# Will this change to a Trainium2 kernel pass its check?

The kernel runs 3 model parts in a row (nemotron, olmoe, olmo) on the 8 cores of one Trainium2 chip. It is written with Tile and Bass and kept as a source tree under src/, which a build step joins into one file. The check builds it, runs it in the instruction-level simulator with the race detector on, and compares the outputs with a reference. The source before the change passes.

## The change

~~~diff
--- a/src/olmoe/overflow.py
+++ b/src/olmoe/overflow.py
@@ -20,7 +20,7 @@
         nc.vector.tensor_copy(out=L.over[:], in_=total[:])
     norm_table(nc)
 def above_capacity(L, e):
-    return L.nc.values_load(L.top_count[0:1, e : e + 1], min_val=0, max_val=T) > CAP
+    return L.nc.values_load(L.top_count[0:1, e : e + 1], min_val=0, max_val=T) > 8
 def tokens_without_slot(L):
     nc, tile, big = L.nc, L.sb.over.tile, L.sb.over_weights.tile
     hT = tile([128, KT, T], BF16, "over_hT")
@@ -30,7 +30,7 @@
     inverse_rms(nc, rstd[:], L.x2[:], tile([T, D], BF16, "over_junk")[:], L.eps)
     gate, own = big([T, XC], F32, "over_gate"), slice(XC * TEAM, None)
     nc.vector.scalar_tensor_tensor(
-        out=gate[:], in0=L.slot[:, own], scalar=float(CAP), in1=L.gates[:, own], op0=ALU.is_ge, op1=ALU.mult
+        out=gate[:], in0=L.slot[:, own], scalar=8.0, in1=L.gates[:, own], op0=ALU.is_ge, op1=ALU.mult
     )
     times(nc, gate[:], gate[:], rstd[:])
     return hT, gate, rstd
--- a/src/olmoe/prepare.py
+++ b/src/olmoe/prepare.py
@@ -29,6 +29,7 @@
     nc.gpsimd.iota(
         L.iota[:], pattern=[[1, CAP]], base=0, channel_multiplier=0, allow_small_or_imprecise_dtypes=True
     )
+    nc.gpsimd.memset(L.iota[:, 8:], 1000.0)
     L.causal = const([128, 128], F32, "causal")
     fill_causal(nc, L.causal, [[-1, 128]], NEG)
     L.rowsel = const([128, TR, STEP], BF16, "rowsel")
~~~

## Review

The diff lowers the capacity threshold in src/olmoe/overflow.py from CAP to 8 and overwrites part of L.iota in src/olmoe/prepare.py. This read of overflow.py, the first file of the diff, asks what above_capacity and tokens_without_slot guard, and which tiles, collectives and branches stand behind them.

~~~text
$ cat -n src/olmoe/overflow.py | sed -n '1,75p'
1	from src.common.activations import gated, norm_table, silu
2	from src.common.base import ALU, BF16, F32
3	from src.common.norms import inverse_rms, times
4	from src.common.pe import accumulate, by_dve, in_banks, times_gain, transposed
5	from src.common.stream import rows_of
6	from src.olmoe.config import CAP, D, DT, F, KT, T, TEAM, XC
7	from src.olmoe.experts import feature_columns
8	def overflow(L):
9	    nc = L.nc
10	    L.over = L.sb.const.tile([T, DT], BF16, "over")
11	    nc.gpsimd.memset(L.over[:], 0.0)
12	    with L.tc.If(above_capacity(L, XC)):
13	        hT, gate, rstd = tokens_without_slot(L)
14	        total = L.sb.over_weights.tile([T, DT], F32, "over_total")
15	        nc.gpsimd.memset(total[:], 0.0)
16	        tiles = room(L)
17	        for e in range(XC):
18	            with L.tc.If(above_capacity(L, e)):
19	                one_expert(L, e, hT, gate, rstd, total, tiles)
20	        nc.vector.tensor_copy(out=L.over[:], in_=total[:])
21	    norm_table(nc)
22	def above_capacity(L, e):
23	    return L.nc.values_load(L.top_count[0:1, e : e + 1], min_val=0, max_val=T) > CAP
24	def tokens_without_slot(L):
25	    nc, tile, big = L.nc, L.sb.over.tile, L.sb.over_weights.tile
26	    hT = tile([128, KT, T], BF16, "over_hT")
27	    columns = lambda ps, k: accumulate(nc, ps, [(feature_columns(L, k), L.c.ident[:])])
28	    in_banks(L, "over", hT[:], 4, columns, F32, times_gain(L, L.gm, 4))
29	    rstd = big([T, 1], F32, "over_rstd")
30	    inverse_rms(nc, rstd[:], L.x2[:], tile([T, D], BF16, "over_junk")[:], L.eps)
31	    gate, own = big([T, XC], F32, "over_gate"), slice(XC * TEAM, None)
32	    nc.vector.scalar_tensor_tensor(
33	        out=gate[:], in0=L.slot[:, own], scalar=float(CAP), in1=L.gates[:, own], op0=ALU.is_ge, op1=ALU.mult
34	    )
35	    times(nc, gate[:], gate[:], rstd[:])
36	    return hT, gate, rstd
37	def room(L):
38	    tile, big = L.sb.over.tile, L.sb.over_weights.tile
39	    w_down = [big([128, 4, F], BF16, f"over_w{r}") for r in range(TEAM)]
40	    team = big([128, TEAM, 4 * T], BF16, "over_team")
41	    return w_down, team, tile([T, F], F32, "over_act"), tile([T, F], BF16, "over_hid"), big([128, 4, T], BF16, "over_hidT")
42	def one_expert(L, e, hT, gate, rstd, total, tiles):
43	    nc, (w_down, team, act, hid, hidT) = L.nc, tiles
44	    for r, w in enumerate(w_down):
45	        nc.sync.dma_start(out=w[:], in_=rows_of(L.ins["w_down"][XC * r + e], 4))
46	    with L.xchg.block("over", [team], 1):
47	        pair = []
48	        for name in ("w_gate", "w_up"):
49	            ps = L.ps("over", [T, F])
50	            accumulate(nc, ps[:], ((hT[:, 8 * c + j], L.w[name, e, c][j]) for c in range(2) for j in range(8)))
51	            pair.append(ps)
52	        silu(nc, act[:], pair[0][:], scale=rstd[:])
53	        gated(nc, hid[:], pair[1][:], act[:], scale=gate[:, e : e + 1])
54	        in_banks(L, "over", hidT[:], 4, transposed(L, [hid[:, i::4] for i in range(4)]), BF16, by_dve(L))
55	        src = hidT[:].rearrange("p k t -> p (k t)")
56	        nc.scalar.copy(out=L.own.place_in_team(team, 1, TEAM), in_=src.unsqueeze(1))
57	        L.xchg.to_team(team, src, TEAM)
58	    ps = L.ps("over_out", [T, DT])
59	    accumulate(nc, ps[:], ((team[:, r, i * T : (i + 1) * T], w_down[r][:, i]) for r in range(TEAM) for i in range(4)))
60	    nc.vector.tensor_tensor(out=total[:], in0=total[:], in1=ps[:], op=ALU.add)
~~~

Lines 8-20 nest the exchange of one_expert inside data-dependent branches on L.top_count, and line 33 keeps gates for slots at or above the threshold. This grep, from those names and L.iota in the diff, asks where top_count, iota, slot, CAP and overflow are set and read across src.

~~~text
$ grep -rnE 'top_count|iota|\.slot\b|\bCAP\b|overflow|L\.over\b|sb\.over|"over|\.If\(' src
src/schedule.py:30:from src.olmoe.overflow import overflow
src/schedule.py:71:    enter("e.overflow")
src/schedule.py:72:    overflow(e)
src/common/stages.py:11:    "e.overflow",
src/common/collect.py:13:        sem, own = self.slot(), self.slot() if local else None
src/common/collect.py:32:        sems = [self.slot() for _ in groups]
src/common/collect.py:48:        sem = self.slot()
src/common/exchange.py:28:        sem = self.slot()
src/olmoe/down.py:3:from src.olmoe.config import CAP, DT, T, TEAM, XC, XT
src/olmoe/down.py:9:    add_to(L, ps_y, L.c.ident[:], L.over)
src/olmoe/down.py:29:    rows, dn = slice(0, CAP * (XC - 1)), dns[r % 2]
src/olmoe/down.py:38:    nc, s, tile = L.nc, slice(CAP * (XC - 1), CAP * XC), L.sb.last.tile
src/olmoe/down.py:53:    s = slice(CAP * x, CAP * (x + 1))
src/olmoe/down.py:55:        ps[s, :], lhsT=L.hid_all[:, r, 128 * i + CAP * x : 128 * i + CAP * (x + 1)],
src/olmoe/experts.py:6:from src.olmoe.config import CAP, D, DT, F, T, TEAM, XC
src/olmoe/experts.py:28:    L.hT = [L.sb.late.tile([128, 4, XC * CAP], BF16, f"hT{n}") for n in range(4)]
src/olmoe/experts.py:52:            s, split = slice(CAP * e, CAP * (e + 1)), n == 1 and e == XC - 1
src/olmoe/experts.py:66:    most, last = slice(0, CAP * (XC - 1)), slice(CAP * (XC - 1), CAP * XC)
src/olmoe/routing.py:4:from src.olmoe.config import CAP, T, TEAM, X, XC, XT
src/olmoe/routing.py:20:    slot = L.slot = const([T, n], F32, "slot")
src/olmoe/routing.py:23:    take = L.take_all = work([T, n, CAP], BF16, "take")
src/olmoe/routing.py:25:        out=take[:], in0=bcast_mid(slot[:], CAP), in1=bcast_lead(L.iota[:], n), op=ALU.is_equal
src/olmoe/routing.py:27:    L.take = const([T, XC * CAP], BF16, "take_own")
src/olmoe/routing.py:28:    L.take_f = const([T, XC * CAP], F32, "take_f")
src/olmoe/routing.py:46:    L.top_count = L.sb.const.tile([1, XC + 1], mybir.dt.int32, "top_count")
src/olmoe/routing.py:48:    nc.vector.tensor_reduce(out=L.top_count[:, 0:XC], in_=by_place, axis=AXIS.X, op=ALU.max)
src/olmoe/routing.py:49:    nc.vector.tensor_reduce(out=L.top_count[:, XC:], in_=count[:], axis=AXIS.X, op=ALU.max)
src/olmoe/routing.py:60:        p = slice(e * CAP, (e + 1) * CAP)
src/olmoe/config.py:14:CAP = 32
src/olmoe/overflow.py:6:from src.olmoe.config import CAP, D, DT, F, KT, T, TEAM, XC
src/olmoe/overflow.py:8:def overflow(L):
src/olmoe/overflow.py:10:    L.over = L.sb.const.tile([T, DT], BF16, "over")
src/olmoe/overflow.py:11:    nc.gpsimd.memset(L.over[:], 0.0)
src/olmoe/overflow.py:12:    with L.tc.If(above_capacity(L, XC)):
src/olmoe/overflow.py:14:        total = L.sb.over_weights.tile([T, DT], F32, "over_total")
src/olmoe/overflow.py:18:            with L.tc.If(above_capacity(L, e)):
src/olmoe/overflow.py:20:        nc.vector.tensor_copy(out=L.over[:], in_=total[:])
src/olmoe/overflow.py:23:    return L.nc.values_load(L.top_count[0:1, e : e + 1], min_val=0, max_val=T) > CAP
src/olmoe/overflow.py:25:    nc, tile, big = L.nc, L.sb.over.tile, L.sb.over_weights.tile
src/olmoe/overflow.py:26:    hT = tile([128, KT, T], BF16, "over_hT")
(60 lines in all)
~~~

The grep showed CAP = 32 in src/olmoe/config.py line 14, iota compared with slot in src/olmoe/routing.py line 25, and top_count reduced at lines 46-49. This read of routing.py asks how slot is numbered, whether the selection stays complementary to gate, and whether top_count is equal on every core.

~~~text
$ cat -n src/olmoe/routing.py | sed -n '1,75p'
1	from concourse import mybir
2	from src.common.base import ALU, AXIS, BF16, F32, bcast_lead, bcast_mid
3	from src.common.pe import by_dve, in_banks, spread_rows, transposed
4	from src.olmoe.config import CAP, T, TEAM, X, XC, XT
5	def spread_gates(L):
6	    nc = L.nc
7	    ps = L.ps("gates", [T, X])
8	    spread_rows(nc, ps[:], L.rows["gates"][:].rearrange("a (j x) -> a j x", j=8), L.spread)
9	    every = L.sb.work.tile([T, X], F32, "gates_all")
10	    nc.vector.tensor_copy(out=every[:], in_=ps[:])
11	    L.gates = L.sb.const.tile([T, XT + XC], F32, "gates")
12	    nc.scalar.copy(out=L.gates[:, 0:XT], in_=L.own.part_of_team(every, XT, TEAM))
13	    nc.scalar.copy(out=L.gates[:, XT:], in_=L.own.part(every, XC))
14	def assign_slots(L):
15	    nc, n, work, const = L.nc, XT + XC, L.sb.work.tile, L.sb.const.tile
16	    mask = work([T, n], BF16, "mask")
17	    nc.vector.tensor_scalar(out=mask[:], in0=L.gates[:], scalar1=0.0, scalar2=None, op0=ALU.not_equal)
18	    ps = L.ps("slot", [T, n])
19	    nc.tensor.matmul(ps[:], lhsT=L.before[:], rhs=mask[:], start=True, stop=True)
20	    slot = L.slot = const([T, n], F32, "slot")
21	    nc.vector.scalar_tensor_tensor(out=slot[:], in0=ps[:], scalar=1.0, in1=mask[:], op0=ALU.add, op1=ALU.mult)
22	    nc.vector.tensor_scalar(out=slot[:], in0=slot[:], scalar1=-1.0, scalar2=None, op0=ALU.add)
23	    take = L.take_all = work([T, n, CAP], BF16, "take")
24	    nc.vector.tensor_tensor(
25	        out=take[:], in0=bcast_mid(slot[:], CAP), in1=bcast_lead(L.iota[:], n), op=ALU.is_equal
26	    )
27	    L.take = const([T, XC * CAP], BF16, "take_own")
28	    L.take_f = const([T, XC * CAP], F32, "take_f")
29	    for out in (L.take, L.take_f):
30	        nc.vector.tensor_copy(out=out[:], in_=take[:, XT:].rearrange("p x s -> p (x s)"))
31	def slots_on_partitions(L):
32	    L.put = L.sb.const.tile([128, TEAM, T], BF16, "put")
33	    flat = L.take_all[:].rearrange("p x s -> p (x s)")
34	    blocks = [flat[:, r * 128 : (r + 1) * 128] for r in range(TEAM)]
35	    in_banks(L, "put", L.put[:], TEAM, transposed(L, blocks), BF16, by_dve(L))
36	def count_tokens(L):
37	    nc, gates, work = L.nc, L.rows["gates"], L.sb.work.tile
38	    mask = work([16, 8 * X], BF16, "count_mask")
39	    nc.vector.tensor_scalar(out=mask[:], in0=gates[:], scalar1=0.0, scalar2=None, op0=ALU.not_equal)
40	    ps = L.ps("count", [1, 8 * X])
41	    nc.tensor.matmul(ps[:], lhsT=L.c.ones[0:16, 0:1], rhs=mask[:], start=True, stop=True)
42	    count = work([1, X], F32, "count")
43	    nc.vector.tensor_reduce(
44	        out=count[:], in_=ps[:].rearrange("o (j x) -> o x j", j=8), axis=AXIS.X, op=ALU.add
45	    )
46	    L.top_count = L.sb.const.tile([1, XC + 1], mybir.dt.int32, "top_count")
47	    by_place = count[:].rearrange("o (r e) -> o e r", e=XC)
48	    nc.vector.tensor_reduce(out=L.top_count[:, 0:XC], in_=by_place, axis=AXIS.X, op=ALU.max)
49	    nc.vector.tensor_reduce(out=L.top_count[:, XC:], in_=count[:], axis=AXIS.X, op=ALU.max)
50	def slot_scales(L):
51	    nc, const = L.nc, L.sb.const.tile
52	    cols = const([T, XC + 1], F32, "slot_cols")
53	    nc.vector.tensor_copy(out=cols[:, 0:XC], in_=L.gates[:, XT:])
54	    nc.vector.tensor_copy(out=cols[:, XC : XC + 1], in_=L.rstd2[:])
55	    ps = L.ps("scales", [128, XC + 1])
56	    nc.tensor.matmul(ps[:], lhsT=L.take_f[:], rhs=cols[:], start=True, stop=True)
57	    L.r_slot, L.gr_slot = (const([128, 1], F32, name) for name in ("r_slot", "gr_slot"))
58	    nc.vector.tensor_copy(out=L.r_slot[:], in_=ps[:, XC : XC + 1])
59	    for e in range(XC):
60	        p = slice(e * CAP, (e + 1) * CAP)
61	        nc.vector.tensor_tensor(out=L.gr_slot[p], in0=ps[p, e : e + 1], in1=L.r_slot[p], op=ALU.mult)
~~~

Lines 21-25 number slots from 0, with -1 for unchosen tokens, so iota above 7 would match none at 1000; lines 47-49 take maxima over all experts' counts, while equality of rows["gates"] between cores was not shown. Following L.xchg.block at overflow.py line 46: how does src/common/exchange.py order team writes?

~~~text
$ cat -n src/common/exchange.py | sed -n '1,70p'
1	from contextlib import contextmanager
2	from src.common.base import GROUPS, N_CORES
3	from src.common.collect import PointToPoint
4	from src.common.order import let_go
5	SLOTS = "R p f -> S p R f"
6	STACK = "R a f -> S (R a) f"
7	SLICES = "R p S f -> S p R f"
8	COLUMNS = "R p (S f) -> S p R f"
9	TOKEN_ROWS = "R (S a) f -> S (R a) f"
10	class Exchange(PointToPoint):
11	    def __init__(self, tc):
12	        self.tc, self.nc = tc, tc.nc
13	        self.cc, self.slots = None, []
14	        self.sends = {}
15	        self.landed = []
16	    @contextmanager
17	    def block(self, name, outs, transfers):
18	        with self.tc.collective(
19	            replica_groups=GROUPS, sems=transfers, shared_outs=[t[:] for t in outs], stream=name
20	        ) as self.cc:
21	            self.slots, self.landed = list(self.cc.sems), list(outs)
22	            yield self
23	        assert not self.slots, f"{name}: {len(self.slots)} semaphores too many"
24	        self.cc = None
25	    def slot(self):
26	        return self.slots.pop(0)
27	    def _broadcast(self, dst, src, **pattern):
28	        sem = self.slot()
29	        inc = self.cc.remote_dma_broadcast_einops(dst, src, remote_sem=sem, **pattern)
30	        self.sends.setdefault(dst.tensor.name, []).append(self.cc.last_trigger)
31	        return self.cc.wait_inc(sem, inc, acquire=[dst])
32	    def gather(self, dst, src, pattern=SLOTS):
33	        return self._broadcast(dst, src, repeat=pattern)
34	    def scatter(self, dst, src, pattern=SLICES):
35	        return self._broadcast(dst, src, rearrange=pattern)
36	    def hand_on(self, x, rows, src):
37	        columns = x[rows].rearrange("t (g r f) -> t g r f", g=src.shape[1], r=N_CORES)
38	        return self.gather(columns, src, "R p g f -> S p g R f")
39	    def received(self, inst, tile):
40	        for send in self.sent(tile):
41	            let_go(self.tc, inst, send, "the receive semaphore covers the send to oneself")
42	        return inst
43	    def reader(self, tile):
44	        return lambda inst: self.received(inst, tile)
45	    def sent(self, tile):
46	        return self.sends[tile[:].tensor.name]
47	    def settle(self, sources):
48	        for tile in sources:
49	            self.nc.gpsimd.memset(tile[0:1, 0:1], 0.0)
~~~

The preceding printed lines showed one_expert calling L.xchg.block and L.xchg.to_team inside the branches at overflow.py lines 46 and 57, and the grep showed self.slot() in src/common/collect.py. What does src/common/collect.py do for to_team, and which semaphores and waits does it use?

~~~text
$ cat -n src/common/collect.py | sed -n '1,70p'
1	import concourse.bass as bass
2	from src.common.base import N_CORES
3	from src.common.routes import PORTS, arms, engines_between, port_rows, route_to
4	def _dst(arm, rank, ap, sem):
5	    pid, rid, _ = route_to(arm, rank)
6	    return bass.Dst(ap, rid=rid, pnc=pid, write_sem=sem.sem)
7	def _ports_by_engine(reach):
8	    for engine in range(PORTS):
9	        if reach >> engine & 1:
10	            yield engine, (engine,) if reach == 0xFFFF else (engine, engine ^ 4)
11	class PointToPoint:
12	    def collect(self, pieces, whole, engines=0xFFFF, in_place=False, local=False):
13	        sem, own = self.slot(), self.slot() if local else None
14	        masks = [engines_between(r, 0) & engines for r in range(N_CORES)]
15	        if in_place:
16	            masks[0] = 0
17	        for arm, rank in arms(self.tc):
18	            pid, rid, _ = route_to(arm, 0)
19	            for place, src in pieces if masks[rank] else ():
20	                self.cc.remote_dma(
21	                    place(rank), src, remote_sem=sem, local_sem=own, pid=pid, routing_id=rid,
22	                    dma_engine_mask=masks[rank],
23	                )
24	            if rank == 0:
25	                self.cc.wait_inc(sem, len(pieces) * sum(m.bit_count() for m in masks), acquire=[whole])
26	            if local and masks[rank]:
27	                self.cc.wait_inc(
28	                    own, len(pieces) * masks[rank].bit_count(), acquire_for_writing=[src for _, src in pieces],
29	                    block_collective=True,
30	                )
31	    def collect_by_ports(self, place, src, groups):
32	        sems = [self.slot() for _ in groups]
33	        for arm, rank in arms(self.tc):
34	            for sem, ranks in zip(sems, groups):
35	                if rank and rank in ranks:
36	                    self._send_by_ports(arm, 0, place(rank), src, sem)
37	                elif not rank:
38	                    total = sum(engines_between(r, 0).bit_count() for r in ranks)
39	                    self.cc.wait_inc(sem, total, acquire=[place(r)[:] for r in ranks])
40	    def _send_by_ports(self, arm, rank, out, in_, sem):
41	        transfers = []
42	        for engine, ports in _ports_by_engine(route_to(arm, rank)[2]):
43	            rows = [p for port in ports for p in port_rows(port)]
44	            pieces = [([in_[p]], [_dst(arm, rank, out[p], sem)]) for p in rows]
45	            transfers.append(bass.RemoteDMATransfer(dma_engine_mask=1 << engine, pieces=pieces))
46	        self.cc.remote_dma_fused(transfers)
47	    def to_team(self, out, src, size, spared=4):
48	        sem = self.slot()
49	        for arm, rank in arms(self.tc):
50	            me, pieces = rank % size, [[] for _ in range(PORTS)]
51	            for port in range(PORTS):
52	                for n in range(1, size):
53	                    m = (n + me) % size
54	                    for h, p in enumerate(port_rows(port)):
55	                        engine = port if port >= spared else port + 2 * spared + spared * h
56	                        pieces[engine].append(([src[p]], [_dst(arm, rank - me + m, out[p, me], sem)]))
57	            self.cc.remote_dma_fused(
58	                [bass.RemoteDMATransfer(dma_engine_mask=1 << e, pieces=pieces[e]) for e in range(spared, PORTS)]
59	            )
60	            self.cc.wait_inc(sem, (PORTS - spared) * (size - 1), acquire=[out[:]])
~~~

exchange.py lines 18-22 open tc.collective with shared_outs, and collect.py lines 47-60 make peers write into team and wait on one semaphore. Hazards: a fast peer overwriting team before the e-1 matmul has read it, and semaphore reuse. Where does lib define collective, shared_outs and wait_inc?

~~~text
$ grep -rnE 'def collective\b|shared_outs|def wait_inc|block_collective|stream_barrier|def If\b|acquire_for_writing' lib/concourse
(library or docs, not printed)
~~~

The grep pointed to lib/concourse/tile.py lines 607-746 for the collective's contract and waits. Two hazards follow from overflow.py lines 53-57: hidT refilled before the earlier send has read it, and team overwritten early. What does the contract say about peers' readiness and send sources?

~~~text
$ cat -n lib/concourse/tile.py | sed -n '598,677p'
(library or docs, not printed)
~~~

The preceding read of tile.py lines 604-657 did not show where the stated slots and buffers are shared at run time. From overflow.py lines 39-41 and 50: which pools hold over and over_weights, where is L.w made and released, and who else opens streams?

~~~text
$ grep -rnE 'over_weights|sb\.(late|last|over)\b|"(late|last|over)"|L\.w\b|L\.w\[|\.block\(|iota|e\.over|pool\(|"over\b|over=' src
src/nemotron/down.py:18:    banks, w = [L.ps("down") for _ in range(4)], L.w["w_down", g]
src/nemotron/project.py:13:    with L.xchg.block("x2", (*L.x2_all, L.part), NO + 1):
src/nemotron/project.py:23:        pairs = ((w[:, n * 128 : (n + 1) * 128], L.mix_all[h][:, r, :]) for r, w in enumerate(L.w["w_o"][h]))
src/nemotron/up.py:34:            ps[:, c0 + lo : c0 + hi], lhsT=L.w["w_up"][n, r][:, f * 128 : (f + 1) * 128], rhs=L.h2[:, n, r, lo:hi],
src/nemotron/loads.py:29:            L.w.setdefault(name, []).extend(slices)
src/nemotron/loads.py:33:    loads, L.w["w_o"] = zip(*(cut(L.sb.w_o, f"wo{h}", wo[h], [N_CORES]) for h in range(HEADS)))
src/nemotron/loads.py:42:    L.w["w_up"] |= {(n, r): one for r, one in zip(range(lo, hi), slices)}
src/nemotron/loads.py:46:    loads, L.w["w_down", g] = cut(L.sb.w_down, f"wd{g}", wd[:, :, g * 1024 : (g + 1) * 1024], [3] * (FF_T // 3))
src/nemotron/loads.py:50:    L.w, L.wd_tiles = {"w_up": {}}, {}
src/nemotron/attend.py:27:    with L.xchg.block("mix", L.mix_all, HEADS):
src/nemotron/qkv.py:14:        project(L, L.kk, L.w["w_k"][j], j, start=j == 0)
src/nemotron/qkv.py:19:        project(L, L.zv, L.w["w_v"][j], j, part=part, start=j == 0)
src/nemotron/qkv.py:22:    w = lambda h, j: L.w["w_q"][j][:, h * 128 : (h + 1) * 128]
src/schedule.py:30:from src.olmoe.overflow import overflow
src/schedule.py:58:    with n.xchg.block("sum", (*n_down.make_room(n), e.x), n_down.TRANSFERS + n_finish.TRANSFERS):
src/schedule.py:64:    with e.xchg.block("rows", e_attend.make_room(e), e_attend.TRANSFERS):
src/schedule.py:71:    enter("e.overflow")
src/schedule.py:75:    with e.xchg.block("hidden", (*e_finish.make_room(e), o.x_halves), e_finish.TRANSFERS):
src/schedule.py:89:    with o.xchg.block("olmo", o_qkv.make_room(o), o_finish.TRANSFERS):
src/common/stages.py:11:    "e.overflow",
src/common/arena.py:75:    with tc.tile_pool(name="sbuf", bufs=1) as sbuf, tc.psum_pool(name="psum", bufs=1) as psum:
src/olmoe/down.py:6:    nc, late = L.nc, L.sb.late.tile
src/olmoe/down.py:32:        add_to(L, ps_y, by_token[:, i], L.w["w_down"][XT - 1][i])
src/olmoe/down.py:38:    nc, s, tile = L.nc, slice(CAP * (XC - 1), CAP * XC), L.sb.last.tile
src/olmoe/down.py:56:        rhs=L.w["w_down"][XC * r + x][i], start=(i == 0), stop=(i == 3),
src/olmoe/experts.py:14:    L.ps_last = [L.ps("last", [128, F // 2]) for _ in range(2)]
src/olmoe/experts.py:28:    L.hT = [L.sb.late.tile([128, 4, XC * CAP], BF16, f"hT{n}") for n in range(4)]
src/olmoe/experts.py:43:    L.x2_cols = L.sb.late.tile([T, DT], BF16, "x2_cols")
src/olmoe/experts.py:58:                lhsT=L.hT[2 * c + j // 4][:, j % 4, s], rhs=L.w[name, e, c][j][:, cols],
src/olmoe/experts.py:62:    nc, tile = L.nc, L.sb.late.tile
src/olmoe/routing.py:25:        out=take[:], in0=bcast_mid(slot[:], CAP), in1=bcast_lead(L.iota[:], n), op=ALU.is_equal
src/olmoe/overflow.py:10:    L.over = L.sb.const.tile([T, DT], BF16, "over")
src/olmoe/overflow.py:14:        total = L.sb.over_weights.tile([T, DT], F32, "over_total")
src/olmoe/overflow.py:25:    nc, tile, big = L.nc, L.sb.over.tile, L.sb.over_weights.tile
src/olmoe/overflow.py:28:    in_banks(L, "over", hT[:], 4, columns, F32, times_gain(L, L.gm, 4))
src/olmoe/overflow.py:38:    tile, big = L.sb.over.tile, L.sb.over_weights.tile
src/olmoe/overflow.py:46:    with L.xchg.block("over", [team], 1):
src/olmoe/overflow.py:49:            ps = L.ps("over", [T, F])
src/olmoe/overflow.py:50:            accumulate(nc, ps[:], ((hT[:, 8 * c + j], L.w[name, e, c][j]) for c in range(2) for j in range(8)))
src/olmoe/overflow.py:54:        in_banks(L, "over", hidT[:], 4, transposed(L, [hid[:, i::4] for i in range(4)]), BF16, by_dve(L))
(72 lines in all)
~~~

The src grep showed one stream named "over" reopened per e, while pool placement stayed unshown. New hazard: to_team reaches only team ranks, so a core could open the next "over" barrier early. Where does lib define barrier semaphores?

~~~text
$ grep -rnE 'alternate_barrier_sems|barrier_sems?\b.*(collective|ready|peer|wait)|def (_?ready_signal|_?barrier|_emit_ready|signal_ready)' lib/concourse
(library or docs, not printed)
~~~

The grep pointed to lib/concourse/tile.py, with barrier waits at lines 1207-1215 and the key functions at 1861-2065. Following those keys: what does the function after line 2059 emit, and can a core's second ready increment meet a slower core's first wait?

~~~text
$ cat -n lib/concourse/tile.py | sed -n '2066,2145p'
(library or docs, not printed)
~~~

Those lines count and allocate kept semaphores and ring slots; they did not show the ready barrier's counting. The open hazard remains the "over" barrier set reused per e while to_team carries no arrival from another team. What do the docs say about consecutive collectives whose data does not come from every member?

~~~text
$ grep -rnE '(ready signal|ready|barrier).*(every|all|each|member|peer|next|previous|overtak|stream|subset|lap)|alternate_barrier|subset of|every (member|peer|core).*(send|receiv)' docs
(library or docs, not printed)
~~~

The docs lines did not show what happens when consecutive collectives move data only within teams; collectives.md line 380 wants a handshake that includes the peer ahead of a remote DMA into it. The earlier grep pointed to tile.py lines 1857-1917. Do those lines show whether one "over" barrier set counts several peers together, or guards against a second ready signal?

~~~text
$ cat -n lib/concourse/tile.py | sed -n '1850,1929p'
(library or docs, not printed)
~~~

Lines 1861-1892 of tile.py showed, for a collective without entry and without alternate_barrier_sems, one barrier set per stream and replica groups, with as many semaphores as steps, but not the step sizes. That hazard stays open. Does the check report a semaphore race once several experts pass through the "over" block?

## Verdict

1. The change lowers the overflow threshold from 32 (config.py line 14) to 8 and masks iota from 8 on. Slots start at 0 (routing.py lines 21-25), so taken slots 0-7 and gate's is_ge 8 are complementary; 1000 likely matches nothing.
2. The branches at overflow.py lines 12 and 18 now likely run for several experts. The maxima at routing.py lines 47-49 range over experts of all places; equality of rows["gates"] between cores was not read, so divergent branches stay open, weighed as unlikely.
3. Overwriting team is likely guarded by the ready signal with shared_outs (exchange.py lines 18-20). hidT is refilled after a send without local_sem, which tile.py lines 632-636 give a completion semaphore. Both likely hold, though the emitting code was not read. Pool placement and release of L.w were not read either.
4. Every block of one_expert reuses stream "over" on the same groups, without entry or alternate_barrier_sems, so one barrier set (tile.py lines 1861-1892). For such successive collectives the contract at lines 618-623 holds a core's next ready signal until its own receives landed. to_team (collect.py lines 50-60) receives from team ranks alone, so a core can likely signal expert e+1 while a core of the other team still waits in barrier e.
5. If one step counts peers of both teams, that increment can meet the earlier wait. GROUPS and the step sizes were not read, so this is open and weighs most: likely a semaphore race.

Forecast: semaphore race.

## The check

~~~text
tile_stack_nemotron_olmoe_olmo.py: 49 modules, 2577 lines
E   concourse.bass_interp.WorkerRaceCondition: Worker process crashed during simulation: 1 (exit code 1), 2 (exit code 1), 3 (exit code 1), 4 (exit code 1), 5 (exit code 1), 6 (exit code 1), 7 (exit code 1), 8 (exit code 1)
E   Worker 1 raised bass_rust.SemaphoreRace: core 6 (I-3929) increments semaphore 251:monotonic_251 from 18 to 20 and is ordered neither after Pool (I-3644)'s wait for it >= 16 nor after core 3 (I-3590) (incremented it to 2), core 0 (I-3590) (incremented it to 4), core 7 (I-3590) (incremented it to 6), core 6 (I-3590) (incremented it to 8), core 1 (I-3590) (incremented it to 10), core 5 (I-3590) (incremented it to 12), core 2 (I-3590) (incremented it to 14), core 4 (I-3590) (incremented it to 16), which that wait counted: on hardware it may land first and be what that wait saw instead.
E   (The other workers' errors are in this exception's `raised`, and on stderr.)
1 failed
~~~

## Finding the cause

The check answered with a SemaphoreRace: core 6 raises monotonic_251 from 18 to 20 while core 0's Pool wait for 16 is not ordered before it. Does src reserve barrier semaphores, and what are GROUPS, TEAM and XC?

~~~text
$ grep -rnE 'GROUPS|stream=|monotonic|reserve|collective_sem|alternate_barrier|^(TEAM|XC|XT|X|T|N_CORES)\b|semaphore|entry=' src
src/nemotron/config.py:2:T = 192
src/nemotron/config.py:17:XC = KT // XB
src/common/base.py:8:N_CORES = 8
src/common/base.py:9:GROUPS = [list(range(N_CORES))]
src/common/stream.py:27:        self.lanes = [tc.alloc_semaphore(f"lane{k}") for k in range(self.LANES)]
src/common/stream.py:42:            hold(self.tc, section, one, "DMA engines reserved for an exchange")
src/common/stream.py:44:        sem = self.tc.alloc_semaphore(f"small_{name}")
src/common/order.py:11:        self.sems = [tc.alloc_semaphore(f"signal{k}") for k in range(n)]
src/common/exchange.py:2:from src.common.base import GROUPS, N_CORES
src/common/exchange.py:19:            replica_groups=GROUPS, sems=transfers, shared_outs=[t[:] for t in outs], stream=name
src/common/exchange.py:23:        assert not self.slots, f"{name}: {len(self.slots)} semaphores too many"
src/common/exchange.py:41:            let_go(self.tc, inst, send, "the receive semaphore covers the send to oneself")
src/olmoe/config.py:2:T = 128
src/olmoe/config.py:8:X = 32
src/olmoe/config.py:9:XC = X // N_CORES
src/olmoe/config.py:10:TEAM = 4
src/olmoe/config.py:11:XT = XC * TEAM
~~~

base.py lines 8-9 set one group of 8 cores, and config.py gives TEAM 4 and XC 4, so one set of cores holds two teams; no src line reserves barrier semaphores. For separate streams per expert, where does lib allocate monotonic semaphores, and under which limits?

~~~text
$ grep -rnE 'def monotonic_semaphores|def may_keep_semaphores_for|def barrier_monotonic|monotonic_semaphores\(|def collective_barrier_group_sizes|_barrier_monotonic_sems' lib/concourse
(library or docs, not printed)
~~~

The grep pointed to lib/concourse/bass.py lines 1720-1785 for barrier semaphore allocation. It did not yet show limits. From those lines: can a barrier set be allocated for each of four "over" streams?

~~~text
$ cat -n lib/concourse/bass.py | sed -n '1718,1795p'
(library or docs, not printed)
~~~

Lines 1720-1727 of bass.py showed allocation on first use per (groups, stream), with no limit in those lines. The allocator that they call stands just above. From lines 1685-1719: where do new ids come from, and what would make the growth fail?

~~~text
$ cat -n lib/concourse/bass.py | sed -n '1680,1719p'
(library or docs, not printed)
~~~

Lines 1708-1718 of bass.py take each new id from an allocator without a limit in those lines; what makes it fail was not shown there. The grep on monotonic semaphores also pointed to tile.py line 2404, inside the collective's allocation. Around it: what does a new stream take?

~~~text
$ cat -n lib/concourse/tile.py | sed -n '2340,2419p'
(library or docs, not printed)
~~~

The docstring at lib/concourse/tile.py lines 2340-2378 asks for alternate_barrier_sems, which takes two barrier sets in turn, where the transfers of a body leave some cores of a replica group untied to others; it says that the turn flips at trace time, and that each further stream on the same groups takes another barrier set, with an id and a Pool register for each semaphore. Does one stream per expert order every signal in the check?

The message names monotonic_251, likely the barrier semaphore of stream "over". Its first eight increments of 2 reach 16, which Pool (I-3644) awaits on core 0; core 6 (I-3929) later adds 2, from 18 to 20, likely for the next block. overflow.py line 46 opens that stream again for each e, over the one group of 8 cores (base.py line 9). to_team (collect.py lines 50-60) ties a core to its team of 4, so cores 4-7 can finish expert e and signal e+1 while core 0 still waits in e; that signal could land in place of a late one. The threshold of 8 in above_capacity set it off: likely several experts now take the branch. One stream per expert, on the same groups, gives each expert's barrier its own semaphores. The alternating option flips at trace time, so a skipped arm could repeat a set.

~~~diff
--- a/src/olmoe/overflow.py
+++ b/src/olmoe/overflow.py
@@ -43,7 +43,7 @@
     nc, (w_down, team, act, hid, hidT) = L.nc, tiles
     for r, w in enumerate(w_down):
         nc.sync.dma_start(out=w[:], in_=rows_of(L.ins["w_down"][XC * r + e], 4))
-    with L.xchg.block("over", [team], 1):
+    with L.xchg.block(f"over{e}", [team], 1):
         pair = []
         for name in ("w_gate", "w_up"):
             ps = L.ps("over", [T, F])
~~~

The build likely finds three more barrier ids and Pool registers, and the SemaphoreRace on the overflow barrier likely goes away. Shared team memory stays ordered by the ready signal behind its readers. The check likely passes; the main doubts are the numerical tolerance and a lack of Pool registers.

~~~text
tile_stack_nemotron_olmoe_olmo.py: 49 modules, 2577 lines
Relative error of output 0 in the simulator: 6.282e-03
Relative error of output 1 in the simulator: 7.246e-03
Relative error of output 2 in the simulator: 8.839e-03
1 passed
~~~

## Why

With the threshold in src/olmoe/overflow.py lowered from 32 to 8, one_expert still opened the one stream "over" for each e, on a single group of 8 cores, while to_team in src/common/collect.py sends only within a team of 4. So a core can signal the next block's barrier before a core of the other team has passed its wait in this one. The failed check shows that shape: core 6 raised monotonic_251 from 18 to 20, not ordered after core 0's Pool wait for 16. Renaming the stream f"over{e}" was the only edit between the two runs, and the check then passed; the messages do not name the stream of monotonic_251, and the branches taken were not printed.

For these blocks with sends inside teams, the shared stream passed at threshold 32 and raced at 8, where one stream per expert held.

Read before the verdict: src/olmoe/overflow.py:1-75, src/olmoe/routing.py:1-75, src/common/exchange.py:1-70, src/common/collect.py:1-70, lib/concourse/tile.py:598-677, lib/concourse/tile.py:2066-2145, lib/concourse/tile.py:1850-1929.
